# Will this change to a Trainium2 kernel pass its check?

The kernel runs 3 model parts in a row (siglip, confl, internlm) on the 8 cores of one Trainium2 chip. It is written with Tile and Bass and kept as a source tree under src/, which a build step joins into one file. The check builds it, runs it in the instruction-level simulator with the race detector on, and compares the outputs with a reference. The source before the change passes.

## The change

~~~diff
--- a/src/common/attention.py
+++ b/src/common/attention.py
@@ -52,7 +52,7 @@
 def out(nc, a, s, n, i, mix, bias, dh, rows):
     nc.vector.wait_ge(s.at_v, n + i + 1)
     nc.vector.tensor_scalar(mix(i % 2, i // 4), region(a, i, dh, rows), bias(i % 2), None, ALU.add).then_inc(s.at_x, 1)
-def run(nc, a, s, n, q, k, v, mix, bias, dh, rows, idle):
+def run(nc, a, s, n, q, k, v, mix, bias, dh, rows, idle, ahead):
     score(nc, a, s, n, 0, q, k)
     peak(nc, a, s, n, 0)
     power(nc, a, s, n, 0)
@@ -68,9 +68,9 @@
                 score(nc, a, s, n, i + 2, q, k)
                 peak(nc, a, s, n, i + 2)
             turn(nc, a, s, n, i)
-            if i + 2 >= COMBOS:
-                warm(nc, a, 2, i % 2)
             keep(nc, a, s, n, i)
+        if i == COMBOS:
+            ahead()
         if i:
             weigh(nc, a, s, n, i - 1, v, dh, rows)
             if (i - 1) % 4 > 1:
--- a/src/confl/attn.py
+++ b/src/confl/attn.py
@@ -9,9 +9,10 @@
     k = lambda hd: a["kT"][rows(hd), 0, :]
     v = lambda c, hd: a["V"][:, c, hd * DH : hd * DH + DH]
     mix = lambda hd, h: a["mixT"][rows(hd), 0, h * 256 : h * 256 + 256]
-    attention.run(nc, a, s, n, q, k, v, mix, lambda hd: 0.0, DH, 64, 6)
-    for h in range(2):
-        lhs = lambda m, u: a["mixT"][:, 0, h * 256 + u * 128 : h * 256 + u * 128 + 128]
-        before = tuple(x + h * y for x, y in zip(pieces, (4, 2, 2)))
-        mlp.down(nc, a, s, h, before, D, lhs, [128], a["cw_o"], [(s.at_x, outs + 2 * h + 2)], stream.at(plan.WO), True, {})
+    out = lambda h: project(nc, a, s, stream, h, outs, tuple(x + h * y for x, y in zip(pieces, (4, 2, 2))))
+    attention.run(nc, a, s, n, q, k, v, mix, lambda hd: 0.0, DH, 64, 5, lambda: out(0))
+    out(1)
+def project(nc, a, s, stream, h, outs, pieces):
+    lhs = lambda m, u: a["mixT"][:, 0, h * 256 + u * 128 : h * 256 + u * 128 + 128]
+    mlp.down(nc, a, s, h, pieces, D, lhs, [128], a["cw_o"], [(s.at_x, outs + 2 * h + 2)], stream.at(plan.WO), True, {})
 
--- a/src/schedule.py
+++ b/src/schedule.py
@@ -156,6 +156,7 @@
     for send in rest:
         send()
     key(7)
+    warm(nc, a, 7, 0)
 def tail(nc, a, s, stream, full):
     got = lambda: chain.collect(nc, a, s, 0, 5, 0.5)
     outputs.send(nc, s, full[1], a["y1_1"][:, :], 1, s.yout1)
--- a/src/siglip/layer.py
+++ b/src/siglip/layer.py
@@ -37,6 +37,8 @@
     exchange.credit(nc, s, s.free, *(a[n][:] for n in ("recv0", "recv1", "hall0", "hall1")))
     nc.gpsimd.wait_ge(s.free, exchange.ARRIVE)
     nc.tensor.wait_ge(s.res_act, 2)
+    attention.run(nc, a, s, 0, q, k, v, mix, bias, DH, 0, 5, lambda: project(nc, a, s, stream, 0))
+    project(nc, a, s, stream, 1)
     loaded = [stream.at(i) for i in (plan.BO, plan.BD, plan.GM, plan.BM)]
     vectors.spread(nc, a, (4, 7, 4, 7), a["brow"][:, 0:4, :], a["normS"], loaded, (s.tab_pe, 0), (s.tab_act, 0))
     nc.tensor.wait_ge(s.tab_act, 4)
@@ -44,9 +46,6 @@
     nc.vector.wait_ge(s.tab_act, 4)
     for h in range(2):
         own.prepare(nc, a, h, a["normS"][:, 0, :])
-    attention.run(nc, a, s, 0, q, k, v, mix, bias, DH, 0, 12)
-    for h in range(2):
-        project(nc, a, s, stream, h)
 def project(nc, a, s, stream, h):
     lhs = lambda m, u: a["mixT"][0:DH, m, h * 256 + u * 128 : h * 256 + u * 128 + 128]
     ready = [(s.at_x, 2 * h + 1), (s.at_x, 2 * h + 2)]
~~~

## Review

The diff moves the output projection of half 0 into attention.run through a new callback named ahead, called when i equals COMBOS. This look, from the first hunk, asks which semaphores, PSUM regions and orders src/common/attention.py uses around run, and whether the loop ever reaches i equal to COMBOS.

~~~text
$ cat -n src/common/attention.py | sed -n '1,80p'
1	from concourse import mybir
2	from src.common.warm import warm
3	ALU = mybir.AluOpType
4	ACT = mybir.ActivationFunctionType
5	AX = mybir.AxisListType
6	COMBOS = 8
7	PV = ((2, 3), (4, 7))
8	def score(nc, a, s, n, i, q, k):
9	    if n + i > 1:
10	        nc.tensor.wait_ge(s.at_e, n + i - 1)
11	    nc.tensor.matmul(a.f32(i % 2), q(i % 2, i // 2), k(i % 2), start=True, stop=True).then_inc(s.at_s, 1)
12	def peak(nc, a, s, n, i):
13	    nc.vector.wait_ge(s.at_s, n + i + 1)
14	    nc.vector.tensor_reduce(a["sm"][:, i % 4, 0:1], a.f32(i % 2), AX.X, ALU.max, negate=True).then_inc(s.at_m, 1)
15	def power(nc, a, s, n, i):
16	    sm = a["sm"][:, i % 4, :]
17	    nc.scalar.wait_ge(s.at_m, n + i + 1)
18	    if n + i > 2:
19	        nc.scalar.wait_ge(s.at_t, n + i - 2)
20	    nc.scalar.activation(a["P"][:, i % 3, :], a.f32(i % 2), ACT.Exp, bias=sm[:, 0:1], accum_out=sm[:, 1:2]).then_inc(s.at_e, 1)
21	def scale(nc, a, s, n, i):
22	    v, sm = nc.vector, a["sm"][:, i % 4, :]
23	    v.wait_ge(s.at_e, n + i + 1)
24	    v.reciprocal(sm[:, 2:3], sm[:, 1:2])
25	    v.drain()
26	    if n + i > 2:
27	        v.wait_ge(s.at_t, n + i - 2)
28	    v.tensor_scalar(a["inverse"][:, i % 3, :], a["ident"][:, :], sm[:, 2:3], None, ALU.mult).then_inc(s.at_p, 1)
29	def turn(nc, a, s, n, i):
30	    t, P, ps = nc.tensor, a["P"][:, i % 3, :], a.f32(5 + i % 2)
31	    t.wait_ge(s.at_p, n + i + 1)
32	    if n + i > 1:
33	        t.wait_ge(s.at_c, n + i - 1)
34	    for c in range(4):
35	        x = t.matmul(ps[:, c * 128 : c * 128 + 128], P[:, c * 128 : c * 128 + 128], a["inverse"][:, i % 3, :], start=True, stop=True, skip_group_check=True)
36	    x.then_inc(s.at_t, 1)
37	def keep(nc, a, s, n, i):
38	    nc.scalar.wait_ge(s.at_t, n + i + 1)
39	    if n + i > 1:
40	        nc.scalar.wait_ge(s.at_v, n + i - 1)
41	    nc.scalar.copy(a["PT"][:, i % 2, :], a.f32(5 + i % 2)).then_inc(s.at_c, 1)
42	def region(a, i, dh, rows):
43	    lo = rows * (i % 2)
44	    return a.bank[PV[i // 4][i % 2]][lo : lo + dh, 0:256]
45	def weigh(nc, a, s, n, i, v, dh, rows):
46	    nc.tensor.wait_ge(s.at_c, n + i + 1)
47	    c0 = (i // 2 % 2) * 128
48	    po = region(a, i, dh, rows)[:, c0 : c0 + 128]
49	    for c in range(4):
50	        x = nc.tensor.matmul(po, v(c, i % 2), a["PT"][:, i % 2, c * 128 : c * 128 + 128], start=c == 0, stop=c == 3, skip_group_check=True)
51	    x.then_inc(s.at_v, 1)
52	def out(nc, a, s, n, i, mix, bias, dh, rows):
53	    nc.vector.wait_ge(s.at_v, n + i + 1)
54	    nc.vector.tensor_scalar(mix(i % 2, i // 4), region(a, i, dh, rows), bias(i % 2), None, ALU.add).then_inc(s.at_x, 1)
55	def run(nc, a, s, n, q, k, v, mix, bias, dh, rows, idle):
56	    score(nc, a, s, n, 0, q, k)
57	    peak(nc, a, s, n, 0)
58	    power(nc, a, s, n, 0)
59	    score(nc, a, s, n, 1, q, k)
60	    peak(nc, a, s, n, 1)
61	    warm(nc, a, idle, PV[0][0])
62	    for i in range(COMBOS + 1):
63	        if i < COMBOS:
64	            if i + 1 < COMBOS:
65	                power(nc, a, s, n, i + 1)
66	            scale(nc, a, s, n, i)
67	            if i + 2 < COMBOS:
68	                score(nc, a, s, n, i + 2, q, k)
69	                peak(nc, a, s, n, i + 2)
70	            turn(nc, a, s, n, i)
71	            if i + 2 >= COMBOS:
72	                warm(nc, a, 2, i % 2)
73	            keep(nc, a, s, n, i)
74	        if i:
75	            weigh(nc, a, s, n, i - 1, v, dh, rows)
76	            if (i - 1) % 4 > 1:
77	                out(nc, a, s, n, i - 1, mix, bias, dh, rows)
~~~

The loop runs i from 0 to COMBOS inclusive, so lines 62 and 74 to 77 let ahead run before weigh and out of combo 7. Scores use banks 0 and 1, turn banks 5 and 6, weigh banks 2, 3, 4 and 7. From the diff's project and warm calls, this look asks which definitions and callers exist for mlp.down, warm, project and attention.run.

~~~text
$ grep -rnE 'def (warm|down|project|spread|prepare|run|collect|key|finish|mean)\b|mlp\.down\(|attention\.run\(|warm\(|project\(|vectors\.spread\(|own\.prepare\(' src
src/schedule.py:67:    def finish():
src/schedule.py:103:    cqkv.project(nc, a, s, stream, 0, 3, (26, 6), C1, {1: lambda: got(1, 2, 0.5), 2: lambda: go(1, 2, 1)})
src/schedule.py:106:    cqkv.project(nc, a, s, stream, 1, 3, (26, 6), C1)
src/schedule.py:133:        conv.project(nc, a, s, stream, h, (40 + 4 * j, 30 + 2 * j, 10 + 2 * j), {})
src/schedule.py:162:    iqkv.project(nc, a, s, 6, got)
src/schedule.py:171:def run(tc, ins, outs):
src/schedule.py:196:        mix.project(nc, a, s, stream)
src/internlm/mix.py:18:def project(nc, a, s, stream):
src/internlm/mix.py:34:def collect(nc, a, s, arrived):
src/internlm/qkv.py:16:def project(nc, a, s, arrived, hook):
src/common/warm.py:1:def warm(nc, a, n, bank):
src/common/mlp.py:21:def down(nc, a, s, h, n, D, lhs, sizes, w, ready, loaded, both, hooks, later=None):
src/common/vectors.py:38:def spread(nc, a, banks, rows, out, loaded, pe, act):
src/common/own.py:15:def prepare(nc, a, h, bias, factor=1.0):
src/common/attention.py:55:def run(nc, a, s, n, q, k, v, mix, bias, dh, rows, idle):
src/common/attention.py:61:    warm(nc, a, idle, PV[0][0])
src/common/attention.py:72:                warm(nc, a, 2, i % 2)
src/confl/ff.py:8:def down(nc, a, s, stream, h, f, n, pieces, load, hooks, later=None):
src/confl/ff.py:11:    mlp.down(nc, a, s, h, pieces, D, lhs, FF, a[f"cw_{f}down"], ready, stream.at(load), False, hooks, later=later)
src/confl/chain.py:4:def collect(nc, a, s, h, k, factor):
src/confl/chain.py:26:    own.prepare(nc, a, h, a["biasL"][:, n, :], (0.5, 1.0, 1.0, 0.5)[n])
src/confl/tables.py:35:    vectors.spread(nc, a, (4, 7, 4, 7), a["rowL"][:, 0:8, :], a["normL"], loaded, (s.tab_pe, 4), (s.tab_act, 4))
src/confl/tables.py:37:    vectors.spread(nc, a, (4,), a["rowL"][:, 8:10, :], a["normO"], (), (s.tab_pe, 8), (s.tab_act, 8))
src/confl/tables.py:38:    vectors.spread(nc, a, (7, 7), a["brow"][:, 4:8, 0:256], a["biasL"], (), (s.tab_pe, 9), (s.tab_act, 9))
src/confl/attn.py:4:def run(nc, a, s, stream, n, outs, pieces):
src/confl/attn.py:12:    attention.run(nc, a, s, n, q, k, v, mix, lambda hd: 0.0, DH, 64, 6)
src/confl/attn.py:16:        mlp.down(nc, a, s, h, before, D, lhs, [128], a["cw_o"], [(s.at_x, outs + 2 * h + 2)], stream.at(plan.WO), True, {})
src/confl/conv.py:63:def project(nc, a, s, stream, h, pieces, hooks):
src/confl/conv.py:65:    mlp.down(nc, a, s, h, pieces, D, lhs, [128], a["cw_pw2"], [(s.cv_act, h + 1)], stream.at(plan.PW2), True, hooks)
src/confl/qkv.py:9:def project(nc, a, s, stream, h, arrived, copies, vec, hooks={}):
src/siglip/layer.py:41:    vectors.spread(nc, a, (4, 7, 4, 7), a["brow"][:, 0:4, :], a["normS"], loaded, (s.tab_pe, 0), (s.tab_act, 0))
src/siglip/layer.py:46:        own.prepare(nc, a, h, a["normS"][:, 0, :])
src/siglip/layer.py:47:    attention.run(nc, a, s, 0, q, k, v, mix, bias, DH, 0, 12)
src/siglip/layer.py:49:        project(nc, a, s, stream, h)
src/siglip/layer.py:50:def project(nc, a, s, stream, h):
src/siglip/layer.py:53:    mlp.down(nc, a, s, h, (6 * h, 3 * h, 3 * h), D, lhs, [DH, DH], a["sw_o"], ready, stream.at(plan.WO), True, {})
src/siglip/layer.py:57:    own.prepare(nc, a, h, a["normS"][:, 1, :])
src/siglip/layer.py:62:def down(nc, a, s, stream, h, hooks):
src/siglip/layer.py:66:    mlp.down(nc, a, s, h, (12 + 6 * h, 6 + 6 * h, 6), D, lhs, FF, a["sw_down"], ready, stream.at(plan.DOWN), False, hooks)
src/siglip/layer.py:67:def collect(nc, a, s, h):
~~~

From the fifth and sixth hunks of the diff, this look asks what order src/siglip/layer.py gives to project, spread and own.prepare, which memory they name and what waits project carries.

~~~text
$ cat -n src/siglip/layer.py | sed -n '1,80p'
1	from concourse import mybir
2	from src.common import attention, exchange, mlp, own, vectors
3	from src.siglip import entry, plan, qkv
4	from src.siglip.config import D, DH, EPS, FF, K, W
5	ACT = mybir.ActivationFunctionType
6	def start(nc, a, s, stream, rows, finish):
7	    for pair in range(2):
8	        for j in range(2):
9	            entry.statistics(nc, a, 2 * pair + j, stream.at(plan.X0 + 2 * pair + j))
10	        entry.normalize(nc, a, s, pair)
11	        if pair == 0:
12	            qkv.scale(nc, a, s, stream, 0)
13	        for j in range(2):
14	            entry.turn(nc, a, s, 2 * pair + j)
15	            entry.keep(nc, a, s, 2 * pair + j)
16	        if pair == 0:
17	            qkv.scale_k(nc, a, s, stream)
18	            finish()
19	        else:
20	            qkv.scale(nc, a, s, stream, 2)
21	        qkv.keys(nc, a, s, pair)
22	    qkv.fold(nc, a, s, stream)
23	    qkv.biases(nc, a, s, rows)
24	    qkv.keep(nc, a, s)
25	    qkv.values(nc, a, s)
26	    entry.residual(nc, a, s)
27	def mixes(nc, a, s, stream):
28	    q = lambda hd, t: a["qT"][0:DH, hd, t * 128 : t * 128 + 128]
29	    k = lambda hd: a["kT"][0:DH, hd, :]
30	    v = lambda c, hd: a["V"][:, c, hd * DH : hd * DH + DH]
31	    mix = lambda hd, h: a["mixT"][0:DH, hd, h * 256 : h * 256 + 256]
32	    bias = lambda hd: a["qkvb"][0:DH, 4 + hd : 5 + hd]
33	    for sem in (s.qk_dve, s.qk_act, s.v_act, s.v_dve):
34	        nc.tensor.wait_ge(sem, 2)
35	    nc.gpsimd.wait_ge(s.v_pe, 4)
36	    nc.gpsimd.wait_ge(s.res_pe, 2)
37	    exchange.credit(nc, s, s.free, *(a[n][:] for n in ("recv0", "recv1", "hall0", "hall1")))
38	    nc.gpsimd.wait_ge(s.free, exchange.ARRIVE)
39	    nc.tensor.wait_ge(s.res_act, 2)
40	    loaded = [stream.at(i) for i in (plan.BO, plan.BD, plan.GM, plan.BM)]
41	    vectors.spread(nc, a, (4, 7, 4, 7), a["brow"][:, 0:4, :], a["normS"], loaded, (s.tab_pe, 0), (s.tab_act, 0))
42	    nc.tensor.wait_ge(s.tab_act, 4)
43	    nc.vector.wait_ge(s.res_act, 2)
44	    nc.vector.wait_ge(s.tab_act, 4)
45	    for h in range(2):
46	        own.prepare(nc, a, h, a["normS"][:, 0, :])
47	    attention.run(nc, a, s, 0, q, k, v, mix, bias, DH, 0, 12)
48	    for h in range(2):
49	        project(nc, a, s, stream, h)
50	def project(nc, a, s, stream, h):
51	    lhs = lambda m, u: a["mixT"][0:DH, m, h * 256 + u * 128 : h * 256 + u * 128 + 128]
52	    ready = [(s.at_x, 2 * h + 1), (s.at_x, 2 * h + 2)]
53	    mlp.down(nc, a, s, h, (6 * h, 3 * h, 3 * h), D, lhs, [DH, DH], a["sw_o"], ready, stream.at(plan.WO), True, {})
54	def settle(nc, a, s, h):
55	    own.average(nc, a, s, h, 0)
56	    own.normalize(nc, a, s, h, 0, W, EPS, a["normS"][:, 2, :], a["normS"][:, 3, :])
57	    own.prepare(nc, a, h, a["normS"][:, 1, :])
58	def up(nc, a, s, stream, h, bias, hooks):
59	    cols = a["sw_up"][:, :, 0:512].rearrange("p c (q m) -> p c m q", m=4)
60	    w = lambda c, m: cols[:, c, m, :] if m < 4 else a["sw_up"][:, c, 512:538]
61	    mlp.up(nc, a, s, h, 5 * h, K, w, FF, ACT.Gelu_apprx_tanh, lambda m: bias[0][:, m : m + 1] if m < 4 else bias[1][:, 0:1], 1, stream.at(plan.UP), hooks)
62	def down(nc, a, s, stream, h, hooks):
63	    lhs = lambda m, u: a[f"hid{h}"][0 : FF[m], m, u * 128 : u * 128 + 128]
64	    ready = [(s.up_act, 5 * h + m + 1) for m in range(5)]
65	    nc.tensor.wait_ge(*stream.at(plan.DOWN_T))
66	    mlp.down(nc, a, s, h, (12 + 6 * h, 6 + 6 * h, 6), D, lhs, FF, a["sw_down"], ready, stream.at(plan.DOWN), False, hooks)
67	def collect(nc, a, s, h):
68	    own.total(nc, a, s, h, 0, W)
69	    own.update(nc, a, s, h, 0, W)
~~~

Those lines show siglip project waiting on at_x and handing counts 6h, 3h, 3h to mlp.down; the definitions are mlp.py 21, warm.py 1, vectors.py 38, own.py 15. From mlp.down in the diff, this look asks which PSUM banks down writes, which engines copy out, and which counts each side waits for.

~~~text
$ cat -n src/common/mlp.py | sed -n '1,60p'
1	from concourse import mybir
2	from src.common import exchange, tokens
3	from src.common.exchange import ARRIVE
4	ACT = mybir.ActivationFunctionType
5	def up(nc, a, s, h, n, K, w, sizes, func, bias, arrived, loaded, hooks):
6	    t, hall, hid = nc.tensor, a[f"hall{h}"], a[f"hid{h}"]
7	    t.wait_ge(s.gat[h], ARRIVE * arrived)
8	    t.wait_ge(*loaded)
9	    for m, rows in enumerate(sizes):
10	        ps = a.f32((n + m) % 2, 256)
11	        if n + m > 1:
12	            t.wait_ge(s.up_act, n + m - 1)
13	        for c in range(K):
14	            i = t.matmul(ps[0:rows, :], w(c, m), tokens.half(hall, c), start=c == 0, stop=c == K - 1)
15	        i.then_inc(s.up_pe, 1)
16	        nc.scalar.wait_ge(s.up_pe, n + m + 1)
17	        nc.scalar.activation(hid[0:rows, m, :], ps[0:rows, :], func, bias=bias(m)[0:rows, 0:1]).then_inc(s.up_act, 1)
18	        hooks.get(m, lambda: None)()
19	def pieces(D):
20	    return [(u, lo, min(512, D - lo)) for u in range(2) for lo in range(0, D, 512)]
21	def down(nc, a, s, h, n, D, lhs, sizes, w, ready, loaded, both, hooks, later=None):
22	    t, part, count = nc.tensor, a[f"part{h}"], len(pieces(D)) // 2
23	    t.wait_ge(*loaded)
24	    t.wait_ge(s.dn_act, n[1])
25	    t.wait_ge(s.dn_dve, n[2])
26	    for q, (u, lo, cols) in enumerate(pieces(D)):
27	        ps, dve = a.f32(2 + q % 2, cols), both and q % 2
28	        if q > 1:
29	            t.wait_ge(*((s.dn_dve, n[2] + q // 2) if dve else (s.dn_act, n[1] + (q // 2 if both else q - 1))))
30	        for m, rows in enumerate(sizes):
31	            if q == 0 or (u == 1 and lo == 0):
32	                t.wait_ge(*ready[m] if q == 0 else ready[-1])
33	            i = t.matmul(ps, lhs(m, u), w[0:rows, m, lo : lo + cols], start=m == 0, stop=m == len(sizes) - 1)
34	        i.then_inc(s.dn_pe, 1)
35	        eng = nc.vector if dve else nc.scalar
36	        eng.wait_ge(s.dn_pe, n[0] + q + 1)
37	        out = part[:, u, lo : lo + cols]
38	        (eng.tensor_copy(out, ps) if dve else eng.copy(out, ps)).then_inc(s.dn_dve if dve else s.dn_act, 1)
39	        hooks.get(q, lambda: None)()
40	        if q % count == count - 1:
41	            u and hooks.get("last", lambda: None)()
42	            copies = n[1] + (q // 2 if both else q) + 1, n[2] + ((q + 1) // 2 if both else 0)
43	            send = lambda u=u, copies=copies: scatter(nc, a, s, h, u, D, copies)
44	            send() if later is None else later.append(send)
45	def scatter(nc, a, s, h, u, D, copies):
46	    nc.gpsimd.wait_ge(s.dn_act, copies[0])
47	    nc.gpsimd.wait_ge(s.dn_dve, copies[1])
48	    exchange.scatter(nc, s, a[f"recv{h}"][:, u : u + 1, 0:D], a[f"part{h}"][:, u : u + 1, 0:D], s.sct[h][u])
~~~

The grep placed vectors.spread at line 38 of src/common/vectors.py, and siglip passes it banks 4, 7, 4, 7 with tab_pe and tab_act. This look asks which engines fill and drain these banks, which waits guard the first writes, and which tiles are read, now that attention and project stand ahead.

~~~text
$ cat -n src/common/vectors.py | sed -n '1,60p'
1	class Vectors:
2	    def __init__(self):
3	        self.n, self.w, self.col, self.loads, self.cuts = 0, 0, {}, [], []
4	    def add(self, name, ap, k=1, blocks=1):
5	        n = ap.shape[0]
6	        self.col[name] = self.w
7	        self.loads.append((self.n, n, ap))
8	        for b in range(blocks):
9	            m = n // blocks
10	            for c in range(k):
11	                self.cuts.append((self.w, self.n + b * m + c, m // k, k))
12	                self.w += 1
13	        self.n += n
14	class Columns:
15	    def __init__(self):
16	        self.w, self.col, self.loads = 0, {}, []
17	    def add(self, name, ap, k=1):
18	        self.col[name] = self.w
19	        self.loads.append((self.w, k, ap))
20	        self.w += k
21	def load_columns(eng, vec, tile, sem):
22	    for lo, k, ap in vec.loads:
23	        eng.dma_start(out=tile[:, lo : lo + k], in_=ap.rearrange("(p k) -> p k", k=k)).then_inc(sem, 16)
24	def load(eng, vec, row, sem):
25	    for lo, n, ap in vec.loads:
26	        eng.dma_start(out=row[:, lo : lo + n], in_=ap.rearrange("(r n) -> r n", r=1)).then_inc(sem, 16)
27	def columns(nc, a, vec, row, ps, loaded, sem, part=slice(None)):
28	    t, one = nc.tensor, a["ident"][0:1, 0:1]
29	    if not part.start:
30	        t.matmul(ps, a["ident"][:, :], a["sel"][:, 0, 16:17].broadcast_to([128, vec.w]), start=True, stop=True, skip_group_check=True)
31	    t.wait_ge(*loaded)
32	    for w, lo, n, k in vec.cuts[part]:
33	        x = t.matmul(ps[0:n, w : w + 1], row[:, lo : lo + (n - 1) * k + 1 : k], one, start=True, stop=True, skip_group_check=True)
34	    x.then_inc(sem, 1)
35	def keep(nc, ps, out, ready, sem):
36	    nc.vector.wait_ge(*ready)
37	    nc.vector.tensor_copy(out, ps).then_inc(sem, 1)
38	def spread(nc, a, banks, rows, out, loaded, pe, act):
39	    t, n, W = nc.tensor, rows.shape[1], rows.shape[2]
40	    per = 512 // W
41	    for load in loaded:
42	        t.wait_ge(*load)
43	    for j in range(0, n, per):
44	        ps, k = a.f32(banks[j // per]), min(per, n - j)
45	        if j // per > 1 or (j and banks[0] == banks[1]):
46	            t.wait_ge(act[0], act[1] + j // per - (banks[0] != banks[1]))
47	        for i in range(k):
48	            x = t.matmul(ps[:, i * W : i * W + W], a["selg"][:, :], rows[:, j + i, :], start=True, stop=True, skip_group_check=True)
49	        x.then_inc(pe[0], 1)
50	        nc.scalar.wait_ge(pe[0], pe[1] + j // per + 1)
51	        nc.scalar.copy(out[:, j : j + k, :], ps[:, 0 : k * W].rearrange("p (i w) -> p i w", i=k)).then_inc(act[0], 1)
~~~

The grep showed attention.run and mlp.down called in src/confl/attn.py and src/siglip/layer.py. From the diff's hunk at line 156 of src/schedule.py, this look asks which calls stand before the added warm in bank 0.

~~~text
$ cat -n src/schedule.py | sed -n '98,172p'
98	    down1(0, {0: lambda: out(1, 1)})
99	    nc.tensor.wait_ge(s.tab_dve, 3)
100	    key(0)
101	    up1(1, {1: lambda: got(0, 2, 0.5), 2: lambda: go(0, 2, 1), 3: lambda: own.launch(nc, a, s, 0, 2, 256, False)})
102	    down1(1, {})
103	    cqkv.project(nc, a, s, stream, 0, 3, (26, 6), C1, {1: lambda: got(1, 2, 0.5), 2: lambda: go(1, 2, 1)})
104	    out(1, 2)
105	    cqkv.rotate(nc, a, s, 0)
106	    cqkv.project(nc, a, s, stream, 1, 3, (26, 6), C1)
107	    table(nc, a, ACT.Exp, 2)
108	    cqkv.rotate(nc, a, s, 1)
109	    for h in range(2):
110	        outputs.send(nc, s, full[0], a[f"y0_{h}"][:, :], h, s.yout0)
111	    attn.run(nc, a, s, stream, 8, 4, (32, 26, 6))
112	    table(nc, a, ACT.Sigmoid, 3)
113	    for h in range(2):
114	        got(h, 3, 1.0)
115	        go(h, 3, 2)
116	        out(h, 3)
117	    key(1)
118	    nc.tensor.wait_ge(s.dn_act, 30)
119	    nc.tensor.wait_ge(s.dn_dve, 10)
120	    conv.glu(nc, a, s, stream, 0, 4, C1)
121	    key(2)
122	    conv.glu(nc, a, s, stream, 1, 4, C1)
123	    table(nc, a, ACT.Silu, 4)
124	    nc.tensor.wait_ge(s.kt_act, 6)
125	    iqkv.fold(nc, a, s, stream, C("ilm_g0"), 0)
126	    conv.taps(nc, a, s)
127	    iqkv.fold(nc, a, s, stream, C("ilm_g1"), 1)
128	    for c in (3, 4):
129	        keys.chunk(nc, a, s, stream, c, (2, 3))
130	    conv.norm(nc, a, s, C1)
131	    nc.tensor.wait_ge(s.kt_act, 10)
132	    for j, h in enumerate((1, 0)):
133	        conv.project(nc, a, s, stream, h, (40 + 4 * j, 30 + 2 * j, 10 + 2 * j), {})
134	    nc.tensor.wait_ge(s.cv_dve, 4)
135	    for h in (1, 0):
136	        got(h, 4, 1.0)
137	        go(h, 4, 3)
138	        out(h, 4)
139	        key(6 - h)
140	    up2 = lambda j, h, hooks: ff.up(nc, a, s, stream, h, "f2", 18 + 4 * j, 5, C("b_f2up"), cplan.F2UP, hooks)
141	    down2 = lambda j, h, hooks, later=None: ff.down(nc, a, s, stream, h, "f2", 18 + 4 * j, (48 + 4 * j, 34 + 4 * j, 14), cplan.F2DOWN, hooks, later)
142	    up2(0, 1, {})
143	    down2(0, 1, {})
144	    up2(1, 0, {3: lambda: got(1, 5, 0.5)})
145	    def last_norm():
146	        own.average(nc, a, s, 1, 5)
147	        chain.final(nc, a, s, 1, 5)
148	        spread.square(nc, a, s)
149	    def last_spread():
150	        spread.average(nc, a, s, 11)
151	        spread.normalize(nc, a, s)
152	    rest = []
153	    down2(1, 0, {0: last_norm, 2: last_spread}, rest)
154	    spread.launch(nc, a, s)
155	    nc.gpsimd.wait_ge(s.gat[1], 96)
156	    for send in rest:
157	        send()
158	    key(7)
159	def tail(nc, a, s, stream, full):
160	    got = lambda: chain.collect(nc, a, s, 0, 5, 0.5)
161	    outputs.send(nc, s, full[1], a["y1_1"][:, :], 1, s.yout1)
162	    iqkv.project(nc, a, s, 6, got)
163	    table(nc, a, ACT.Exp, 5)
164	    own.average(nc, a, s, 0, 5)
165	    iqkv.rotate(nc, a, s, stream)
166	    chain.final(nc, a, s, 0, 5)
167	    nc.gpsimd.wait_ge(s.y_dve, 4)
168	    outputs.send(nc, s, full[1], a["y1_0"][:, :], 0, s.yout1)
169	    scores.cached(nc, a, s)
170	    scores.softmax(nc, a, s)
171	def run(tc, ins, outs):
172	    nc = tc.nc
~~~

mlp.down uses banks 2 and 3 with dn_act and dn_dve waits; spread fills banks 4 and 7 and drains them on nc.scalar; key(7), the last line of its function before the change, follows last_norm, last_spread and rest. From the added warm in bank 0, this look asks which lines of src/ take PSUM banks, especially bank 0.

~~~text
$ grep -rnE '\.f32\(|\.bank\[|def (key|got|go|out) |key = |nc\.tensor\.matmul\(|PSUM|psum' src
src/schedule.py:35:    ps, loaded = a.f32(7, vs.w), (s.vec_in, 16 * len(vs.loads))
src/schedule.py:62:    key = lambda c: keys.chunk(nc, a, s, stream, c, (4, 7))
src/schedule.py:68:        vectors.keep(nc, a.f32(7, vs.w), a["vecS"][:, 0 : vs.w], (s.vec_pe, 2), s.vec_dve)
src/schedule.py:84:    vectors.columns(nc, a, vt, a["rowT"], a.f32(4, 15), (s.vec_in3, 16), s.vec_pe)
src/schedule.py:85:    vectors.keep(nc, a.f32(4, 15), a["taps"][:, :], (s.vec_pe, 3), s.vec_dve)
src/internlm/mix.py:6:    t, ps = nc.tensor, a.f32(5, 256)
src/internlm/mix.py:24:            x = t.matmul(a.f32(bank), a["mixI"][:, g * 128 : g * 128 + 128], a["iw_o"][:, g, n * 512 : n * 512 + 512], start=g == 0, stop=g == 1)
src/internlm/mix.py:28:        (eng.tensor_copy if n % 2 else eng.copy)(part[:, n * 512 : n * 512 + 512], a.f32(bank)).then_inc(sem, 1)
src/internlm/mix.py:35:    t, ps, recv = nc.tensor, a.f32(6, 256), flat(a["recv0"])
src/internlm/spread.py:17:    nc.tensor.matmul(a.f32(BANK, 1), a["gsum"][:, :], a["mv"][:, 1, 0:1], start=True, stop=True).then_inc(s.il_pe, 1)
src/internlm/spread.py:21:    v.tensor_scalar(tot[:, 1:2], a.f32(BANK, 1), -1.0 / 256, -EPS, ALU.mult, ALU.add)
src/internlm/scores.py:7:    t, ps = nc.tensor, a.f32(2, 256)
src/internlm/scores.py:18:        x = t.transpose(a.f32(3, 256)[:, g * 128 : g * 128 + 128], a["sT"][:, g * 128 : g * 128 + 128], a["ident32"][:, :])
src/internlm/scores.py:21:    v, sc = a.f32(3, 256).rearrange("p (g s) -> p g s", g=2), nc.scalar
src/internlm/qkv.py:29:        x = t.matmul(a.f32(0), hI[:, c % 8, :], a["iw_qkv"][:, c, :], start=c == 0, stop=c == K - 1)
src/internlm/qkv.py:33:    t, v, ps = nc.tensor, nc.vector, a.f32(0)
src/common/warm.py:4:        nc.tensor.matmul(a.f32(bank), a["ident"][:, :], zeros, start=True, stop=True, skip_group_check=True)
src/common/arena.py:12:        self.bank = [nc.alloc_psum_tensor(f"bank{i}", [128, 512], F32) for i in range(BANKS)]
src/common/arena.py:21:        return [self.t[n][(slice(None),) * len(self.t[n].shape)] for n in names] + [self.bank[b][:, :] for b in banks]
src/common/arena.py:25:        return self.bank[i][:, 0:n]
src/common/arena.py:27:        return self.bank[i][:, :].bitcast(BF16)[:, 0:n]
src/common/mlp.py:10:        ps = a.f32((n + m) % 2, 256)
src/common/mlp.py:27:        ps, dve = a.f32(2 + q % 2, cols), both and q % 2
src/common/vectors.py:44:        ps, k = a.f32(banks[j // per]), min(per, n - j)
src/common/own.py:8:    t, ps, recv, sel = nc.tensor, a.f32(BANK + h, W), a[f"recv{h}"], a["sel"]
src/common/own.py:22:    v.scalar_tensor_tensor(x, a.f32(BANK + h, W), factor, x, ALU.mult, ALU.add)
src/common/own.py:34:    nc.tensor.matmul(a.f32(BANK + h, 2), a["gsum"][:, :], a["mv"][:, h, :], start=True, stop=True).then_inc(s.own_pe[h], 1)
src/common/own.py:36:    v, ps, tot = nc.vector, a.f32(BANK + h, 2), a["tot"][:, h, :]
src/common/attention.py:11:    nc.tensor.matmul(a.f32(i % 2), q(i % 2, i // 2), k(i % 2), start=True, stop=True).then_inc(s.at_s, 1)
src/common/attention.py:14:    nc.vector.tensor_reduce(a["sm"][:, i % 4, 0:1], a.f32(i % 2), AX.X, ALU.max, negate=True).then_inc(s.at_m, 1)
src/common/attention.py:20:    nc.scalar.activation(a["P"][:, i % 3, :], a.f32(i % 2), ACT.Exp, bias=sm[:, 0:1], accum_out=sm[:, 1:2]).then_inc(s.at_e, 1)
src/common/attention.py:30:    t, P, ps = nc.tensor, a["P"][:, i % 3, :], a.f32(5 + i % 2)
src/common/attention.py:41:    nc.scalar.copy(a["PT"][:, i % 2, :], a.f32(5 + i % 2)).then_inc(s.at_c, 1)
src/common/attention.py:44:    return a.bank[PV[i // 4][i % 2]][lo : lo + dh, 0:256]
src/common/attention.py:50:        x = nc.tensor.matmul(po, v(c, i % 2), a["PT"][:, i % 2, c * 128 : c * 128 + 128], start=c == 0, stop=c == 3, skip_group_check=True)
src/confl/chain.py:8:    v, t, x, y, ps = nc.vector, nc.tensor, a["xown"][:, h, :], a[f"y0_{h}"], a.f32(own.BANK + h, Ws)
src/confl/conv.py:18:            x = t.matmul(a.f32(GLU[h][i], 256), w[:, i, c, :], tokens.half(hall, c), start=c == 0, stop=c == K - 1)
src/confl/conv.py:21:    nc.scalar.activation(a["sig"][:, h, :], a.f32(GLU[h][1], 256), ACT.Sigmoid, bias=vec("b_gate")).then_inc(s.glu_act, 1)
src/confl/conv.py:24:    nc.vector.scalar_tensor_tensor(a["uT"][:, 7 + 256 * h : 263 + 256 * h], a.f32(GLU[h][0], 256), vec("b_u"), a["sig"][:, h, :], ALU.add, ALU.mult).then_inc(s.glu_dve, 1)
src/confl/conv.py:30:            x = p.matmul(a.f32(CV[t], 128), a["uT"][:, t * 128 + j : t * 128 + j + 128], a["diag"][:, j, :], start=j == 0, stop=j == TAPS - 1)
(54 lines in all)
~~~

The grep cut its list at 40 of 54 lines, and showed bank 0 at internlm/qkv.py 29 and 33 and in mlp.up, with src/internlm/spread.py 17 and 21 using BANK. last_spread runs before the added warm. This look asks which bank BANK is, and what orders the vector read of it.

~~~text
$ cat -n src/internlm/spread.py | sed -n '1,50p'
1	from concourse import mybir
2	from src.common import exchange
3	from src.common.rsqrt import rsqrt
4	from src.internlm.config import EPS
5	ALU = mybir.AluOpType
6	AX = mybir.AxisListType
7	BANK = 6
8	def square(nc, a, s):
9	    v, y, tmp = nc.vector, a["y1_1"][:, :], a["tmp1"][:, 0:256]
10	    v.drain()
11	    v.tensor_tensor(tmp, y, y, ALU.mult)
12	    v.drain()
13	    v.tensor_reduce(a["mv"][:, 1, 0:1], tmp, AX.X, ALU.add).then_inc(s.il_sq, 1)
14	def average(nc, a, s, own_done):
15	    nc.tensor.wait_ge(s.il_sq, 1)
16	    nc.tensor.wait_ge(s.own_dve[1], own_done)
17	    nc.tensor.matmul(a.f32(BANK, 1), a["gsum"][:, :], a["mv"][:, 1, 0:1], start=True, stop=True).then_inc(s.il_pe, 1)
18	def normalize(nc, a, s):
19	    v, tot, xn = nc.vector, a["tot"][:, 1, :], a["xn1"][:, 0:256]
20	    v.wait_ge(s.il_pe, 1)
21	    v.tensor_scalar(tot[:, 1:2], a.f32(BANK, 1), -1.0 / 256, -EPS, ALU.mult, ALU.add)
22	    r = rsqrt(v, tot[:, 1:2], a["nw"][:, 1, :, 0:1])
23	    v.drain()
24	    v.tensor_scalar(xn, a["y1_1"][:, :], r, None, ALU.mult)
25	    v.drain()
26	    v.transpose(a["hsend1"][:, 0:256].rearrange("p (c t) -> p c t", c=8), xn.rearrange("p (q c) -> p c q", c=8)).then_inc(s.il_dve, 1)
27	def launch(nc, a, s):
28	    nc.gpsimd.wait_ge(s.il_dve, 1)
29	    exchange.gather(nc, s, a["hall1"][:, :, 0:256], a["hsend1"][:, 0:256], s.gat[1])
~~~

BANK is 6 at spread.py line 7, so last_spread does not touch bank 0. The fifth and sixth hunks put the spread of brow into normS and own.prepare behind attention and project. From those names, this look asks where brow, normS, selg, xown, P, PT, inverse, sm, part0 and mixT are placed and who shares their bytes.

~~~text
$ grep -rnE '["'"'"'](brow|normS|selg|xown|PT?|inverse|sm|part[01]|mixT|rowL|qkvb)["'"'"']|part\{h\}|[" ](brow|normS|selg|part0|inverse|mixT) ' src
src/schedule.py:19:LAST = "vN idiag iPT v0 v1 v2 v3 mixI iw_o part0 recv0 perm y1_1 sel y2 y2all"
src/internlm/mix.py:19:    t, part = nc.tensor, flat(a["part0"])
src/common/mlp.py:22:    t, part, count = nc.tensor, a[f"part{h}"], len(pieces(D)) // 2
src/common/mlp.py:48:    exchange.scatter(nc, s, a[f"recv{h}"][:, u : u + 1, 0:D], a[f"part{h}"][:, u : u + 1, 0:D], s.sct[h][u])
src/common/consts.py:6:    ident, sel, gsum, selg, perm, fold = (a[n] for n in ("ident", "sel", "gsum", "selg", "perm", "fold"))
src/common/plan.py:15:    yield chain(0, 2176, ("ident", [128, 128], BF), ("sel", [128, 2, 32], BF), ("gsum", [128, 128], F), ("selg", [4, 128], BF), ("perm", [128, 128], BF),
src/common/plan.py:18:                ("brow", [4, 8, 288], BF), ("qkvb", [128, 6], F), ("biasL", [128, 4, 256], BF))
src/common/plan.py:19:    yield chain(11072, 22528, ("xown", [128, 2, 288], F), ("xn0", [128, 288], BF), ("xn1", [128, 288], BF), ("tmp0", [128, 288], F), ("tmp1", [128, 288], F),
src/common/plan.py:22:    yield chain(22528, 55296, ("hall0", [128, 8, 288], BF), ("hall1", [128, 8, 288], BF), ("part0", [128, 2, 1152], BF), ("part1", [128, 2, 1152], BF),
src/common/plan.py:27:    yield chain(55296, 67776, ("qT", [128, 2, 512], BF), ("kT", [128, 2, 512], BF), ("V", [128, 4, 144], BF), ("P", [128, 3, 512], BF),
src/common/plan.py:28:                ("PT", [128, 2, 512], BF), ("mixT", [128, 2, 512], BF), ("sm", [128, 4, 4], F))
src/common/plan.py:35:    yield chain(68288, 70336, ("inverse", [128, 3, 128], BF))
src/common/plan.py:36:    yield chain(77536, 86272, ("rowL", [4, 10, 256], BF))
src/common/plan.py:48:    yield chain(86272, 94464, ("normS", [128, 4, 288], BF), ("normL", [128, 8, 256], BF))
src/common/vectors.py:48:            x = t.matmul(ps[:, i * W : i * W + W], a["selg"][:, :], rows[:, j + i, :], start=True, stop=True, skip_group_check=True)
src/common/own.py:16:    x = a["xown"][:, h, 0 : bias.shape[1]]
src/common/own.py:19:    v, x = nc.vector, a["xown"][:, h, 0:W]
src/common/own.py:27:    v.bn_stats(st, a["xown"][:, h, 0:W])
src/common/own.py:45:    v.scalar_tensor_tensor(tmp, a["xown"][:, h, 0:W], mean, gain, ALU.subtract, ALU.mult)
src/common/attention.py:14:    nc.vector.tensor_reduce(a["sm"][:, i % 4, 0:1], a.f32(i % 2), AX.X, ALU.max, negate=True).then_inc(s.at_m, 1)
src/common/attention.py:16:    sm = a["sm"][:, i % 4, :]
src/common/attention.py:20:    nc.scalar.activation(a["P"][:, i % 3, :], a.f32(i % 2), ACT.Exp, bias=sm[:, 0:1], accum_out=sm[:, 1:2]).then_inc(s.at_e, 1)
src/common/attention.py:22:    v, sm = nc.vector, a["sm"][:, i % 4, :]
src/common/attention.py:28:    v.tensor_scalar(a["inverse"][:, i % 3, :], a["ident"][:, :], sm[:, 2:3], None, ALU.mult).then_inc(s.at_p, 1)
src/common/attention.py:30:    t, P, ps = nc.tensor, a["P"][:, i % 3, :], a.f32(5 + i % 2)
src/common/attention.py:35:        x = t.matmul(ps[:, c * 128 : c * 128 + 128], P[:, c * 128 : c * 128 + 128], a["inverse"][:, i % 3, :], start=True, stop=True, skip_group_check=True)
src/common/attention.py:41:    nc.scalar.copy(a["PT"][:, i % 2, :], a.f32(5 + i % 2)).then_inc(s.at_c, 1)
src/common/attention.py:50:        x = nc.tensor.matmul(po, v(c, i % 2), a["PT"][:, i % 2, c * 128 : c * 128 + 128], start=c == 0, stop=c == 3, skip_group_check=True)
src/confl/chain.py:8:    v, t, x, y, ps = nc.vector, nc.tensor, a["xown"][:, h, :], a[f"y0_{h}"], a.f32(own.BANK + h, Ws)
src/confl/chain.py:28:    v, x, tmp, (gain, bias) = nc.vector, a["xown"][:, h, 0:W], a[f"tmp{h}"][:, 0:W], norm(a, 4)
src/confl/tables.py:35:    vectors.spread(nc, a, (4, 7, 4, 7), a["rowL"][:, 0:8, :], a["normL"], loaded, (s.tab_pe, 4), (s.tab_act, 4))
src/confl/tables.py:37:    vectors.spread(nc, a, (4,), a["rowL"][:, 8:10, :], a["normO"], (), (s.tab_pe, 8), (s.tab_act, 8))
src/confl/tables.py:38:    vectors.spread(nc, a, (7, 7), a["brow"][:, 4:8, 0:256], a["biasL"], (), (s.tab_pe, 9), (s.tab_act, 9))
src/confl/attn.py:11:    mix = lambda hd, h: a["mixT"][rows(hd), 0, h * 256 : h * 256 + 256]
src/confl/attn.py:14:        lhs = lambda m, u: a["mixT"][:, 0, h * 256 + u * 128 : h * 256 + u * 128 + 128]
src/confl/plan.py:19:    row = lambda n: put(ROW[n][0], a["brow"][:, ROW[n][1], 0:256], g(n).rearrange("(g w) -> g w", g=4))
src/confl/plan.py:38:            put(NORMS + 2 * i + j, a["rowL"][:, 2 * i + j, :], g(("g_", "b_")[j] + n).rearrange("(g w) -> g w", g=4))
src/confl/conv.py:62:            nc.scalar.activation(a["mixT"][:, 0, h * 256 : h * 256 + 256], a.b16(5 + h, 256), ACT.Silu, bias=vec("b_dw"), scale=vec("g_dw")).then_inc(s.cv_act, 1)
src/confl/conv.py:64:    lhs = lambda m, u: a["mixT"][:, 0, h * 256 + u * 128 : h * 256 + u * 128 + 128]
src/siglip/layer.py:31:    mix = lambda hd, h: a["mixT"][0:DH, hd, h * 256 : h * 256 + 256]
(50 lines in all)
~~~

src/common/plan.py places brow before 11072, xown at 11072, part0 and part1 in the chain at 22528, P, PT, mixT and sm in the chain at 55296, inverse at 68288 and normS at 86272; sharers were cut short. This look asks which other chains overlap those ranges, so that late brow reads or normS writes could meet live tiles.

~~~text
$ cat -n src/common/plan.py | sed -n '1,70p'
1	from concourse import mybir
2	BF, F = mybir.dt.bfloat16, mybir.dt.float32
3	SLAB = 208896
4	def chain(o, end, *items):
5	    out = {}
6	    for name, shape, dtype in items:
7	        n = 4 if dtype == F else 2
8	        for s in shape[1:]:
9	            n *= s
10	        out[name] = (o, shape, dtype)
11	        o += -(-n // 32) * 32
12	    assert o <= end, (items[0][0], o, end)
13	    return out
14	def tables():
15	    yield chain(0, 2176, ("ident", [128, 128], BF), ("sel", [128, 2, 32], BF), ("gsum", [128, 128], F), ("selg", [4, 128], BF), ("perm", [128, 128], BF),
16	                ("fold", [128, 32], F), ("ident32", [128, 128], F), ("junk", [128, 8], F))
17	    yield chain(2176, 11072, ("biasA", [128, 9], BF), ("gainA", [128, 9], F), ("colC", [128, 96], BF), ("vecS", [128, 64], F), ("vecC", [128, 96], F), ("taps", [128, 15], F),
18	                ("brow", [4, 8, 288], BF), ("qkvb", [128, 6], F), ("biasL", [128, 4, 256], BF))
19	    yield chain(11072, 22528, ("xown", [128, 2, 288], F), ("xn0", [128, 288], BF), ("xn1", [128, 288], BF), ("tmp0", [128, 288], F), ("tmp1", [128, 288], F),
20	                ("normO", [128, 2, 256], BF), ("hsend0", [128, 288], BF), ("hsend1", [128, 288], BF), ("st", [128, 2, 6], F),
21	                ("mv", [128, 2, 2], F), ("tot", [128, 2, 4], F), ("nw", [128, 2, 2, 4], F), ("y0_0", [128, 288], BF), ("y0_1", [128, 288], BF), ("y1_0", [128, 256], BF), ("y1_1", [128, 256], BF), ("y2", [128, 256], BF))
22	    yield chain(22528, 55296, ("hall0", [128, 8, 288], BF), ("hall1", [128, 8, 288], BF), ("part0", [128, 2, 1152], BF), ("part1", [128, 2, 1152], BF),
23	                ("recv0", [128, 2, 1152], BF), ("recv1", [128, 2, 1152], BF), ("hid0", [128, 5, 256], BF), ("hid1", [128, 5, 256], BF))
24	    yield chain(22528, 50176, ("h1", [128, 9, 512], BF), ("xnat", [128, 4, 1152], BF), ("xn1_0", [128, 1152], BF), ("xn1_1", [128, 1152], BF),
25	                ("st1", [128, 4, 3, 6], F), ("mv1", [128, 4, 2], F), ("nx1", [128, 2, 2], F), ("nw1", [128, 2, 2, 2], F), ("x64", [64, 1152], BF))
26	    yield chain(50176, 55296, ("y2all", [128, 8, 256], BF))
27	    yield chain(55296, 67776, ("qT", [128, 2, 512], BF), ("kT", [128, 2, 512], BF), ("V", [128, 4, 144], BF), ("P", [128, 3, 512], BF),
28	                ("PT", [128, 2, 512], BF), ("mixT", [128, 2, 512], BF), ("sm", [128, 4, 4], F))
29	    yield chain(67776, 86272, ("cs", [128, 2, 4, 32], BF), ("cexp", [128, 8, 128], BF), ("cosT", [128, 512], BF), ("sinT", [128, 512], BF), ("swap", [128, 128], BF),
30	                ("diag", [128, 15, 128], BF), ("uT", [128, 526], BF), ("qraw", [128, 512], BF), ("kraw", [128, 512], BF), ("vraw", [128, 2, 256], BF), ("rt", [128, 2, 256], F),
31	                ("sig", [128, 2, 256], F), ("cst", [128, 4, 6], F), ("cmv", [128, 4, 2], F), ("csq", [128, 2, 4], F), ("ctot", [128, 2, 4], F), ("cstall", [128, 8, 8], F), ("cn", [128, 4, 128], BF))
32	    yield chain(67776, 86272, ("hI", [128, 8, 128], BF), ("it1", [128, 384], F), ("it2", [128, 384], F), ("rot", [128, 384], F), ("vN", [128, 128], BF),
33	                ("snew", [128, 2], F), ("qb", [128, 256], BF), ("qI", [128, 128, 2], BF), ("sT", [128, 256], F), ("im", [128, 4], F), ("isum", [128, 8], F),
34	                ("iP", [128, 2, 128], F), ("iPb", [128, 2, 128], BF), ("idiag", [128, 2, 128], BF), ("iPT", [128, 128, 2], BF), ("mixI", [128, 256], BF))
35	    yield chain(68288, 70336, ("inverse", [128, 3, 128], BF))
36	    yield chain(77536, 86272, ("rowL", [4, 10, 256], BF))
37	    yield chain(94880, 128480, ("sw_qkv", [128, 3, 9, 144], BF), ("sw_o", [72, 2, 1152], BF), ("sw_up", [128, 9, 538], BF), ("sw_down", [128, 5, 1152], BF))
38	    yield chain(94464, 102656, ("v0", [128, 32, 128], BF))
39	    yield chain(144864, 153056, ("v1", [128, 32, 128], BF))
40	    yield chain(102656, 110848, ("iw_o", [128, 2, 2048], BF))
41	    yield chain(112096, 128480, ("v2", [128, 32, 128], BF), ("v3", [128, 32, 128], BF))
42	    yield chain(128480, 175584, ("cw_f1up", [128, 8, 512], BF), ("cw_f1down", [128, 4, 1024], BF), ("cw_qkv", [128, 3, 8, 128], BF), ("cw_o", [128, 1, 1024], BF),
43	                ("cw_pw1", [128, 2, 8, 128], BF), ("cw_pw2", [128, 1, 1024], BF), ("cw_f2up", [128, 8, 512], BF), ("cw_f2down", [128, 4, 1024], BF))
44	    yield chain(128480, 144864, ("iw_qkv", [128, 16, 512], BF))
45	    yield chain(175584, SLAB, ("kTc", [128, 128, 128], BF), ("ics", [128, 2, 64], BF))
46	    yield chain(55296, 67776, ("rowS", [1, 5632], BF))
47	    yield chain(191968, 208352, ("rowT", [1, 1920], BF), ("sg_qkv", [128, 3, 9, 144], BF))
48	    yield chain(86272, 94464, ("normS", [128, 4, 288], BF), ("normL", [128, 8, 256], BF))
~~~

In plan.py the chain from 86272 holds normS and normL, one after the other; brow's chain and xown's chain have no second chain over them. This look asks who waits on tab_pe and tab_act, where mixes and own stages stand, what ready ff.down passes, and what warm's zeros read.

~~~text
$ grep -rnE 'tab_(pe|act)|ready = |zeros|layer\.|own\.(average|total|update|normalize|launch)|^BANK|tables\.[a-z]+\(|mixes' src
src/schedule.py:66:    out = lambda h, k: own.launch(nc, a, s, h, k, 256)
src/schedule.py:72:    siglip.mixes(nc, a, s, stream)
src/schedule.py:76:    own.launch(nc, a, s, 0, 0, 288)
src/schedule.py:78:    tables.norms(nc, a, s, stream)
src/schedule.py:79:    nc.vector.wait_ge(s.tab_act, 11)
src/schedule.py:80:    nc.tensor.wait_ge(s.tab_act, 11)
src/schedule.py:83:    siglip.up(nc, a, s, stream, 0, up_bias, {0: lambda: siglip.settle(nc, a, s, 1), 1: lambda: own.launch(nc, a, s, 1, 0, 288)})
src/schedule.py:89:    tables.expand(nc, a, s, stream, a["taps"])
src/schedule.py:94:    tables.turn(nc, a, s)
src/schedule.py:101:    up1(1, {1: lambda: got(0, 2, 0.5), 2: lambda: go(0, 2, 1), 3: lambda: own.launch(nc, a, s, 0, 2, 256, False)})
src/schedule.py:146:        own.average(nc, a, s, 1, 5)
src/schedule.py:164:    own.average(nc, a, s, 0, 5)
src/internlm/spread.py:7:BANK = 6
src/common/warm.py:2:    zeros = a["sel"][:, 0, 16:17].broadcast_to([128, 512])
src/common/warm.py:4:        nc.tensor.matmul(a.f32(bank), a["ident"][:, :], zeros, start=True, stop=True, skip_group_check=True)
src/common/arena.py:5:BANKS = 8
src/common/own.py:6:BANK = 5
src/common/sems.py:4:vec_in cst_dve cst_pool vec_pe vec_dve rot_pe rot_dve rot_act tab_pe tab_dve tab_act
src/confl/ff.py:10:    ready = [(s.up_act, n + m + 1) for m in range(len(FF))]
src/confl/chain.py:5:    own.total(nc, a, s, h, k, W)
src/confl/chain.py:6:    own.update(nc, a, s, h, k, W, factor)
src/confl/chain.py:9:    own.total(nc, a, s, h, k, Ws)
src/confl/chain.py:24:    own.average(nc, a, s, h, k)
src/confl/chain.py:25:    own.normalize(nc, a, s, h, k, W, EPS, *norm(a, n))
src/confl/tables.py:28:    x.then_inc(s.tab_pe, 1)
src/confl/tables.py:29:    v.wait_ge(s.tab_pe, 12)
src/confl/tables.py:35:    vectors.spread(nc, a, (4, 7, 4, 7), a["rowL"][:, 0:8, :], a["normL"], loaded, (s.tab_pe, 4), (s.tab_act, 4))
src/confl/tables.py:36:    nc.tensor.wait_ge(s.tab_act, 8)
src/confl/tables.py:37:    vectors.spread(nc, a, (4,), a["rowL"][:, 8:10, :], a["normO"], (), (s.tab_pe, 8), (s.tab_act, 8))
src/confl/tables.py:38:    vectors.spread(nc, a, (7, 7), a["brow"][:, 4:8, 0:256], a["biasL"], (), (s.tab_pe, 9), (s.tab_act, 9))
src/siglip/layer.py:27:def mixes(nc, a, s, stream):
src/siglip/layer.py:41:    vectors.spread(nc, a, (4, 7, 4, 7), a["brow"][:, 0:4, :], a["normS"], loaded, (s.tab_pe, 0), (s.tab_act, 0))
src/siglip/layer.py:42:    nc.tensor.wait_ge(s.tab_act, 4)
src/siglip/layer.py:44:    nc.vector.wait_ge(s.tab_act, 4)
src/siglip/layer.py:52:    ready = [(s.at_x, 2 * h + 1), (s.at_x, 2 * h + 2)]
src/siglip/layer.py:55:    own.average(nc, a, s, h, 0)
src/siglip/layer.py:56:    own.normalize(nc, a, s, h, 0, W, EPS, a["normS"][:, 2, :], a["normS"][:, 3, :])
src/siglip/layer.py:64:    ready = [(s.up_act, 5 * h + m + 1) for m in range(5)]
src/siglip/layer.py:68:    own.total(nc, a, s, h, 0, W)
src/siglip/layer.py:69:    own.update(nc, a, s, h, 0, W)
(41 lines in all)
~~~

Outside spread, tab_act is awaited at layer.py 42 and 44, schedule.py 79 and 80 and tables.py 36; ff.down's ready holds an up_act count for each chunk of FF; warm reads ident and sel. The moved own.prepare now runs just before the own stages. This look asks what prepare changes, and whether update drains or waits before reading it.

~~~text
$ cat -n src/common/own.py | sed -n '1,60p'
1	from concourse import mybir
2	from src.common import exchange
3	from src.common.exchange import ARRIVE
4	from src.common.rsqrt import rsqrt
5	ALU = mybir.AluOpType
6	BANK = 5
7	def total(nc, a, s, h, k, W):
8	    t, ps, recv, sel = nc.tensor, a.f32(BANK + h, W), a[f"recv{h}"], a["sel"]
9	    t.wait_ge(s.own_dve[h], 2 * k)
10	    for u in range(2):
11	        t.wait_ge(s.sct[h][u], ARRIVE * (k + 1))
12	        for g in range(4):
13	            i = t.matmul(ps[32 * g : 32 * g + 32, :], sel[:, u, :], recv[:, u, g * W : g * W + W], start=u == 0, stop=u == 1, skip_group_check=True)
14	    i.then_inc(s.own_pe[h], 1)
15	def prepare(nc, a, h, bias, factor=1.0):
16	    x = a["xown"][:, h, 0 : bias.shape[1]]
17	    nc.vector.scalar_tensor_tensor(x, bias, factor, x, ALU.mult, ALU.add)
18	def update(nc, a, s, h, k, W, factor=1.0):
19	    v, x = nc.vector, a["xown"][:, h, 0:W]
20	    v.drain()
21	    v.wait_ge(s.own_pe[h], 2 * k + 1)
22	    v.scalar_tensor_tensor(x, a.f32(BANK + h, W), factor, x, ALU.mult, ALU.add)
23	    v.drain()
24	    rows(nc, a, s, h, W)
25	def rows(nc, a, s, h, W):
26	    v, st, mv = nc.vector, a["st"][:, h, :], a["mv"][:, h, :]
27	    v.bn_stats(st, a["xown"][:, h, 0:W])
28	    v.drain()
29	    v.bn_aggr(mv, st)
30	    v.drain()
31	    v.scalar_tensor_tensor(mv[:, 1:2], mv[:, 0:1], mv[:, 0:1], mv[:, 1:2], ALU.mult, ALU.add).then_inc(s.own_dve[h], 1)
32	def average(nc, a, s, h, k):
33	    nc.tensor.wait_ge(s.own_dve[h], 2 * k + 1)
34	    nc.tensor.matmul(a.f32(BANK + h, 2), a["gsum"][:, :], a["mv"][:, h, :], start=True, stop=True).then_inc(s.own_pe[h], 1)
35	def moments(nc, a, s, h, k, eps):
36	    v, ps, tot = nc.vector, a.f32(BANK + h, 2), a["tot"][:, h, :]
37	    v.wait_ge(s.own_pe[h], 2 * k + 2)
38	    v.tensor_scalar(tot[:, 1:2], ps[:, 1:2], eps, None, ALU.add)
39	    v.drain()
40	    v.scalar_tensor_tensor(tot[:, 2:3], ps[:, 0:1], ps[:, 0:1], tot[:, 1:2], ALU.mult, ALU.subtract)
41	    return ps[:, 0:1], rsqrt(v, tot[:, 2:3], a["nw"][:, h, :, 0:1])
42	def normalize(nc, a, s, h, k, W, eps, gain, bias):
43	    v, xn, tmp, K = nc.vector, a[f"xn{h}"][:, 0:W], a[f"tmp{h}"][:, 0:W], W // 32
44	    mean, r = moments(nc, a, s, h, k, eps)
45	    v.scalar_tensor_tensor(tmp, a["xown"][:, h, 0:W], mean, gain, ALU.subtract, ALU.mult)
46	    v.drain()
47	    v.scalar_tensor_tensor(xn, tmp, r, bias, ALU.mult, ALU.add)
48	    v.drain()
49	    v.transpose(a[f"hsend{h}"][:, 0:W].rearrange("p (c t) -> p c t", c=K), xn.rearrange("p (q c) -> p c q", c=K)).then_inc(s.own_dve[h], 1)
50	def launch(nc, a, s, h, k, W, hold=True):
51	    nc.gpsimd.wait_ge(s.own_dve[h], 2 * k + 2)
52	    exchange.gather(nc, s, a[f"hall{h}"][:, :, 0:W], a[f"hsend{h}"][:, 0:W], s.gat[h])
53	    if hold:
54	        nc.gpsimd.wait_ge(s.gat[h], ARRIVE * (k + 1))
~~~

own.update drains and waits on own_pe at lines 20 and 21 before reading xown, so the late prepare is ordered, and total waits on own_dve and sct. The known risks are closed by read lines, except the warm import in schedule.py and the inside of stream.at, which were not read. What does the check show on the changed kernel?

## Verdict

1. The change emits output projection 0 before weigh and out of combo 7, moves siglip's spread and own.prepare behind both projections, and changes warm calls.
2. Banks 2 and 3: attention.py 44 gives them to combos 0 to 3. out(2) and out(3) raise at_x to 1 and 2; siglip waits for both (layer.py 52, mlp.py 32) and confl for outs + 2. Bank 2 is written after at_x 1, its own reader. Closed.
3. Engine order: turn(7), keep(7) and out(6) precede the projection, whose waits need nothing from weigh(7) or out(7). weigh(7) uses bank 7. No cycle.
4. mixT: out(6) and out(7) write half 1, columns from 256; projection 0 reads half 0. Closed.
5. Banks 4 and 7: attention used to follow tab_act 4; now spread follows project(1), which waits for at_x 3 and 4, after both readers. Closed.
6. brow, normS, xown: plan.py lays no attention, part or mixT tile over them. Line 44 of layer.py still guards prepare; own.py 20 drains before update reads xown. Closed.
7. Bank 0: ff.py 10 and mlp.py 32 make down2 wait for every up_act, so the readers are done before the added warm; spread.py uses bank 6. Closed.
8. The heaviest risk is item 2, and it comes out safe. Open: the import of warm in schedule.py and stream.at were not read; both are likely harmless.

Forecast: passes.

## The check

~~~text
tile_stack_siglip_confl_internlm.py: 37 modules, 1365 lines
Relative error of output 0 in the simulator: 3.649e-03
Relative error of output 1 in the simulator: 4.975e-03
Relative error of output 2 in the simulator: 6.442e-03
1 passed
~~~

## What the pass rests on

The check printed 1 passed, with relative errors of 3.649e-03, 4.975e-03 and 6.442e-03 for the outputs. Attention now stands ahead of spread, and bank 7 serves both: out(7) reads it and spread's second row writes it. Does the place of project(1), with its at_x 4 wait, between them decide the result?

In siglip's mixes the tensor wait for at_x 4 inside project(1) keeps spread's second row, written to bank 7 without a wait of its own (vectors.py 45), behind out(7), which reads bank 7 on nc.vector after at_v. With spread placed ahead of project(1), the vector copies of project(0) precede out(7), and the later tensor waits before that row are weigh(7)'s for at_c 8 (attention.py 46) and spread's for its loads (vectors.py 41 and 42); none is for at_x 4. Nothing then orders the read of bank 7 against the tensor write, so the race detector should stop the run.

~~~diff
--- a/src/siglip/layer.py
+++ b/src/siglip/layer.py
@@ -38,9 +38,9 @@
     nc.gpsimd.wait_ge(s.free, exchange.ARRIVE)
     nc.tensor.wait_ge(s.res_act, 2)
     attention.run(nc, a, s, 0, q, k, v, mix, bias, DH, 0, 5, lambda: project(nc, a, s, stream, 0))
-    project(nc, a, s, stream, 1)
     loaded = [stream.at(i) for i in (plan.BO, plan.BD, plan.GM, plan.BM)]
     vectors.spread(nc, a, (4, 7, 4, 7), a["brow"][:, 0:4, :], a["normS"], loaded, (s.tab_pe, 0), (s.tab_act, 0))
+    project(nc, a, s, stream, 1)
     nc.tensor.wait_ge(s.tab_act, 4)
     nc.vector.wait_ge(s.res_act, 2)
     nc.vector.wait_ge(s.tab_act, 4)
~~~

Data race: the run should stop with a RaceCondition on bank 7 between the vector read of out(7) at attention.py line 54 and the tensor write of spread at vectors.py line 48.

~~~text
tile_stack_siglip_confl_internlm.py: 37 modules, 1365 lines
E   concourse.bass_interp.WorkerRaceCondition: Worker process crashed during simulation: 1 (exit code 1), 2 (exit code 1), 3 (exit code 1), 4 (exit code 1), 5 (exit code 1), 6 (exit code 1), 7 (exit code 1), 8 (exit code 1)
E   Worker 1 raised bass_rust.PsumBankConflict: PSUM bank conflict (core 0): DVE READ(bank7) and the earlier PE WRITE(bank7) both use PSUM bank 7, partitions 0-31, and nothing orders them: the earlier instruction is PE instruction #327 and engine DVE is only synchronized with PE instructions through #325. Two engines may not access one 2048-byte PSUM bank within the same 32-partition quadrant at the same time, reads included and whether or not their bytes overlap (here partitions 0-127 on PE and 0-71 on DVE): the bank is one single-ported RAM per partition and the hardware does not arbitrate. On trn2 the NEFF runs to completion and NRT reports TRAINIUM_NC_ERROR_TYPE_PSUM_COLLISION (NRT_EXEC_COMPLETED_WITH_ERR, code 1004), a colliding read can return corrupted data and a colliding Activation or DVE write is mostly dropped; measured for every pairing of a PE write, an Activation read or write and a DVE read or write in one block, clean across quadrants and across banks. Order the two with a semaphore wait, or put them on different banks. (neuron-cc's scheduler fences such pairs, in a p
E   Prior Instruction I-1048 :  PE Matmult out=[dt.float32@bank7_set:[[512, 128], [1, 288]]] in=[dt.bfloat16@timed_kernel/brow_108_set+288:[[2304, 4], [1, 288]], dt.bfloat16@timed_kernel/selg_97_set:[[128, 4], [1, 128]]] start_tensor_calc=True stop_tensor_calc=True tile_size=(32, 128) tile_position=(0, 0)  update:S[tab_pe]++1 layer=timed_kernel
E   Current Instruction I-1040 : DVE TensorScalarPtr wait:S[at_v]>=8 out=[dt.bfloat16@timed_kernel/mixT_151_set+768:[[1024, 72], [1, 256]]] in=[dt.float32@bank7_set:[[512, 72], [1, 256]], dt.float32@timed_kernel/qkvb_109_set+5:[[6, 72], [1, 1]]] op0=AluOpType.add reverse0=False op1=AluOpType.bypass reverse1=False apply_transpose=False is_tensor_scalar_addr=False is_scalar_tensor_tensor=False is_tensor_tensor_scan=False negate_second_output=False  update:S[at_x]++1 layer=timed_kernel
E   Prior WRITE AP: PhysicalAccessPattern(ap=[[512, 128], [1, 288]], offset=0, dtype=dt.float32, dynamic_ap_info=None, memref='bank7', memsetref='bank7_set', shape_register=None, bass_ap=None)
E   Current READ AP: PhysicalAccessPattern(ap=[[512, 72], [1, 256]], offset=0, dtype=dt.float32, dynamic_ap_info=None, memref='bank7', memsetref='bank7_set', shape_register=None, bass_ap=None)
E   Prior Instruction Traceback:
E     File "test_sim_stack_siglip_confl_internlm.py", line 1161, in test_tile_stack_siglip_confl_internlm
E       _rtest()
E     File "test_sim_stack_siglip_confl_internlm.py", line 867, in test_tile_stack_siglip_confl_internlm
E       _ret = tile_stack_siglip_confl_internlm_kernel(tc, ins, outs)
E     File "src/main.py:6, in tile_stack_siglip_confl_internlm_kernel
E       schedule__run(tc, ins, outs)
E     File "src/schedule.py:184, in schedule__run
E       schedule__blocks(nc, a, s, stream, vs, vc, vt, full)
E     File "src/schedule.py:72, in schedule__blocks
E       siglip_layer__mixes(nc, a, s, stream)
E     File "src/siglip/layer.py:42, in siglip_layer__mixes
E       common_vectors__spread(nc, a, (4, 7, 4, 7), a["brow"][:, 0:4, :], a["normS"], loaded, (s.tab_pe, 0), (s.tab_act, 0))
E     File "src/common/vectors.py:48, in common_vectors__spread
E       x = t.matmul(ps[:, i * W : i * W + W], a["selg"][:, :], rows[:, j + i, :], start=True, stop=True, skip_group_check=True)
E   Current Instruction Traceback:
E     File "test_sim_stack_siglip_confl_internlm.py", line 1161, in test_tile_stack_siglip_confl_internlm
E       _rtest()
E     File "test_sim_stack_siglip_confl_internlm.py", line 867, in test_tile_stack_siglip_confl_internlm
E       _ret = tile_stack_siglip_confl_internlm_kernel(tc, ins, outs)
E     File "src/main.py:6, in tile_stack_siglip_confl_internlm_kernel
E       schedule__run(tc, ins, outs)
E     File "src/schedule.py:184, in schedule__run
E       schedule__blocks(nc, a, s, stream, vs, vc, vt, full)
E     File "src/schedule.py:72, in schedule__blocks
E       siglip_layer__mixes(nc, a, s, stream)
E     File "src/siglip/layer.py:40, in siglip_layer__mixes
E       common_attention__run(nc, a, s, 0, q, k, v, mix, bias, siglip_config__DH, 0, 5, lambda: siglip_layer__project(nc, a, s, stream, 0))
E     File "src/common/attention.py:77, in common_attention__run
E       common_attention__out(nc, a, s, n, i - 1, mix, bias, dh, rows)
E     File "src/common/attention.py:54, in common_attention__out
E       nc.vector.tensor_scalar(mix(i % 2, i // 4), common_attention__region(a, i, dh, rows), bias(i % 2), None, common_attention__ALU.add).then_inc(s.at_x, 1)
E   (The other workers' errors are in this exception's `raised`, and on stderr.)
1 failed
~~~

## Why

In src/siglip/layer.py, project(1) stands between attention.run and spread. Its tensor wait for at_x 4 follows out(7), the vector read of bank 7, so spread's second row, which vectors.py writes to bank 7 without a wait of its own, comes after that read. With spread moved ahead of project(1), the run failed with PsumBankConflict at exactly these two instructions. That patch moved all of project(1), so the at_x 4 wait is not isolated from its later dn_dve waits; the early projection of half 0, the late own.prepare and the changed warm calls are not isolated either.

In siglip's mixes, between attention's and spread's uses of bank 7, the source before the change had the tensor wait for tab_act 4 and the version that passed the one for at_x 4; the version that failed had no tensor wait for out(7) there.

Read before the verdict: src/common/attention.py:1-80, src/siglip/layer.py:1-80, src/common/mlp.py:1-60, src/common/vectors.py:1-60, src/schedule.py:98-172, src/internlm/spread.py:1-50, src/common/plan.py:1-70, src/common/own.py:1-60.
